# Will this change to a Trainium2 kernel pass its check?

The kernel runs 3 model parts in a row (vith, minicpm2, bitnet) on the 8 cores of one Trainium2 chip. It is written with Tile and Bass and kept as a source tree under src/, which a build step joins into one file. The check builds it, runs it in the instruction-level simulator with the race detector on, and compares the outputs with a reference. The source before the change passes.

## The change

~~~diff
--- a/src/bitnet/attention.py
+++ b/src/bitnet/attention.py
@@ -31,7 +31,7 @@
     for at, heads, b in pairs():
         nc.tensor.matmul(cols[:, heads, b], lhsT=kT[:, at, :], rhs=q[:, heads, b], start=True, stop=True)
     new = k.scratch((P, c.HEADS, SEQ), F32, "row32", 3)
-    nc.gpsimd.tensor_mul(by_group(new[:]), by_group(q), grouped(k.buf("b_turned")[:, c.HEADS :, :]))
+    nc.vector.tensor_mul(by_group(new[:]), by_group(q), grouped(k.buf("b_turned")[:, c.HEADS :, :]))
     flat = k.scratch((PAST, c.HEADS, SEQ), F32, "row32", 3)
     nc.vector.tensor_copy(flat[:], cols)
     rows = k.bank("sc", (HALF, 2, PAST + 1))
--- a/src/bitnet/plan.py
+++ b/src/bitnet/plan.py
@@ -22,8 +22,8 @@
     a.buf("b_wqkv", (P, c.TILES, Q_OWN + 2 * KV_OWN), BF16, "m_qkvA", "b_qkv")
     a.buf("b_wo", (P, c.TILES, Q_OWN), BF16, "m_ffnA2", "b_out")
     a.buf("b_wg", (P, c.TILES, FF_OWN), BF16, "m_ffnA2", "b_ffn")
-    a.buf("b_wu", (P, c.TILES, FF_OWN), BF16, "m_ffnB2", "b_ffn", over="m_wgu")
-    a.buf("b_wd", (c.FF_P, CORES, c.FF_TILES, Q_OWN), BF16, "m_ffnB", "end")
+    a.buf("b_wu", (P, c.TILES, FF_OWN), BF16, "m_ffnB2", "b_ffn", over="v_hidden")
+    a.buf("b_wd", (c.FF_P, CORES, c.FF_TILES, Q_OWN), BF16, "m_ffnB2", "end")
     a.buf("b_rope", (P, P), BF16, "start", "b_attn")
     a.buf("b_gm", (c.T, Q_OWN), BF16, "start", "b_out")
     a.buf("b_rms", (P, c.T), F32, "b_out", "b_ffn")
--- a/src/common/arena.py
+++ b/src/common/arena.py
@@ -42,7 +42,7 @@
         b = self.buffers[name] = Buffer(name, tuple(shape), dtype, self.at[first], self.at[last], over)
         if over:
             base = self.buffers[over]
-            assert base.last < b.first and b.bytes <= base.bytes, name
+            assert max(base.last, base.held) < b.first and b.bytes <= base.bytes, name
             base.held = b.last
     def solve(self):
         rng, best = random.Random(1), None
--- a/src/common/matmul.py
+++ b/src/common/matmul.py
@@ -3,8 +3,8 @@
     for i, (lhsT, rhs) in enumerate(pairs):
         inst = nc.tensor.matmul(out, lhsT=lhsT, rhs=rhs, start=i == 0, stop=i == last)
     return inst
-def keep_warm(k, n, ring="sc"):
-    out = k.bank(ring, (128, 512))
+def keep_warm(k, n):
+    out = k.bank("sc", (128, 512))
     for _ in range(n):
         k.nc.tensor.matmul(out, lhsT=k.buf("ident")[:], rhs=k.buf("warm")[:], start=True, stop=True)
 def fold(nc, out, ident, parts):
--- a/src/common/softmax.py
+++ b/src/common/softmax.py
@@ -1,6 +1,5 @@
 from dataclasses import dataclass
 from src.common.dims import ACT, ALU, AX, BF16, F32, P
-from src.common.matmul import keep_warm
 @dataclass
 class Item:
     t: int
@@ -38,7 +37,6 @@
             exponentials(k, it, rows[it.t].total(it.h))
         if it := at(i - 1):
             turn(k, it)
-        keep_warm(k, 1, "mm")
         if it := at(i - 2):
             rows[it.t].mix(it, values)
             if it.h == heads - 1:
--- a/src/minicpm2/plan.py
+++ b/src/minicpm2/plan.py
@@ -22,8 +22,8 @@
     a.buf("m_wqkv", (P, c.TILES, Q + 2 * K), BF16, "v_attn", "m_qkvB")
     for half in range(2):
         a.buf(f"m_wo{half}", (P, c.TILES // 2, c.D), BF16, "v_attn", "m_ffnA")
-    a.buf("m_wgu", (P, 2, c.TILES, c.FF_TILES * c.FF_P), BF16, "v_ffnA", "m_ffnB")
-    a.buf("m_wdown", (c.FF_P, c.FF_TILES, c.D), BF16, "v_ffnB", "m_ffnB2")
+    a.buf("m_wgu", (P, 2, c.TILES, c.FF_TILES * c.FF_P), BF16, "m_qkvA", "m_ffnB", over="v_hidden")
+    a.buf("m_wdown", (c.FF_P, c.FF_TILES, c.D), BF16, "v_ffnA", "m_ffnB2")
     a.buf("m_qA", (P, c.T), BF16, "m_qkvA", "m_qkvB")
     a.buf("m_qB", (c.HD, c.T), BF16, "m_qkvA", "m_qkvB")
     a.buf("m_kk", (P, c.T), BF16, "m_qkvA", "m_qkvB")
--- a/src/schedule.py
+++ b/src/schedule.py
@@ -7,7 +7,7 @@
 from src.bitnet import qkv as b_qkv
 from src.bitnet import rope as b_rope
 from src.common import consts, vectors
-from src.common.exchange import Wire, box
+from src.common.exchange import Wire
 from src.common.groups import A, B
 from src.common.matmul import keep_warm
 from src.common.order import gpsimd_behind
@@ -55,6 +55,7 @@
     b_rope.load(k)
     b_out_proj.load_gain(k)
     stream.issue(v_plan.LOADS)
+    v_plan.load_hidden(k, stream)
     consts.make(k)
     v_norm_in.load_own_rows(k, pid)
     stats = [v_norm_in.statistics(k, t) for t in A.range]
@@ -83,24 +84,23 @@
     warm = lambda times, n: (call(keep_warm, k, n) for _ in range(times))
     v_ffn.fold_bias(k)
     run(v_out_proj.project(k, A))
-    run(weave(v_out_proj.normalize(k, A), *spread(chain(*warm(3, 4)), 1, times=3)))
+    run(weave(v_out_proj.normalize(k, A), *spread(chain(*warm(3, 2)), 1, times=3)))
     run(v_out_proj.project(k, B))
-    run(weave(v_out_proj.normalize(k, B), *spread(chain(*warm(3, 4)), 1, times=3)))
+    run(weave(v_out_proj.normalize(k, B), *spread(chain(*warm(3, 2)), 1, times=3)))
     keep_warm(k, 6)
 def vith_to_minicpm2(k, stream):
     keys = b_cache.turn_keys(k)
-    m_plan.load_hidden(k, stream)
+    stream.issue(m_plan.DOWN_LOADS)
     run(weave(v_ffn.run(k, A), *spread(keys, 3, times=7)))
-    stream.issue(m_plan.DOWN_LOADS)
     first = chain(call(v_handover.finish, k, A), m_norm_in.run(k, A))
     run(weave(v_ffn.run(k, B), *spread(keys, 1, times=8), (6, first, 0)))
-    keep_warm(k, 8)
     stream.trickle(6)
+    m_plan.load_hidden(k, stream)
     stream.issue(b_plan.LOADS[:3])
+    keep_warm(k, 4)
     run(m_qkv.heads(k, A), call(v_handover.finish, k, B), m_norm_in.run(k, B))
     run(weave(m_attention.run(k, A), (3, v_handover.rows(k, A), 0)))
 def minicpm2_to_bitnet(k, stream):
-    keep_warm(k, 6)
     b_cache.load_values(k, stream)
     run(m_qkv.heads(k, B))
     run(m_out_proj.project(k, A))
@@ -108,11 +108,10 @@
     second, loads = m_out_proj.normalize(k, B), call(stream.issue, b_plan.LOADS[3:5])
     store = chain(call(gpsimd_behind, k, k.buf("m_x1B")[:, 0, :]), call(v_handover.store, k))
     run(weave(m_ffn.run(k, A), (3, chain(m_out_proj.project(k, B), loads, store), 0), *spread(second, 4)))
-    b_plan.load_down(k, stream)
     first = chain(call(m_handover.finish, k, A), b_norm_in.run(k))
-    ffn = [(6, first, 0), (8, m_handover.turn_rows(k, A), 0), (9, call(stream.issue, b_plan.LOADS[5:]), 0)]
-    ffn += [(9, call(b_norm_in.send_rows, k), 0)]
-    run(weave(m_ffn.run(k, B), *ffn))
+    loads = chain(call(stream.issue, b_plan.LOADS[5:]), call(b_plan.load_down, k, stream))
+    ffn = [(6, first, 0), (8, m_handover.turn_rows(k, A), 0), (9, loads, 0)]
+    run(weave(m_ffn.run(k, B), *ffn, (9, call(b_norm_in.send_rows, k), 0)))
 def bitnet(k):
     b_norm_in.in_order(k)
     b_qkv.run(k)
@@ -121,20 +120,19 @@
     m_handover.store(k, A)
     b_attention.run(k)
     b_attention.send(k)
-    keep_warm(k, 8)
-    m_handover.finish(k, B)
-    run(m_handover.turn_rows(k, B))
+    keep_warm(k, 4)
     b_out_proj.project(k)
     b_out_proj.send(k)
-    keep_warm(k, 16)
+    m_handover.finish(k, B)
+    keep_warm(k, 3)
     b_out_proj.turn(k)
     b_out_proj.inverse_rms(k)
-    m_handover.send_rows(k, B)
     b_ffn.up(k)
     b_ffn.send(k)
-    keep_warm(k, 22)
-    gpsimd_behind(k, box(k, "B1", 1))
+    run(m_handover.turn_rows(k, B))
+    m_handover.send_rows(k, B)
+    keep_warm(k, 8)
+    b_ffn.down(k)
     m_handover.store(k, B)
-    b_ffn.down(k)
     b_ffn.output(k, k.outs[2])
 
--- a/src/vith/ffn.py
+++ b/src/vith/ffn.py
@@ -3,9 +3,10 @@
 from src.common.exchange import box, scatter_tiles
 from src.common.groups import by_owner
 from src.common.matmul import accumulate
+from src.vith import plan
 from src.vith.config import C as c
 def fold_bias(k):
-    nc, w, n = k.nc, k.buf("v_wup"), c.FF_TILES
+    nc, w, n = k.nc, plan.w_up(k), c.FF_TILES
     b = k.scratch((P, c.TILES), BF16, "v_bm", 1)
     nc.vector.tensor_copy(b[:], vectors.cols(k, "vith_b_m"))
     acc = k.bank("st", (P, n))
@@ -14,15 +15,16 @@
     nc.vector.tensor_add(k.buf("v_bup")[:], acc, vectors.cols(k, "vith_b_up"))
 def up(k, g):
     nc, h, hid = k.nc, box(k, f"{g.name}0", CORES, c.TILES, g.mine), k.buf(f"v_hid{g.name}")
+    w_up = plan.w_up(k)
     for f in range(c.FF_TILES):
         acc = k.bank("mm", (P, g.tokens))
         cols = slice(f * P, (f + 1) * P)
-        accumulate(nc, acc, [(k.buf("v_wup")[:, i, cols], by_owner(h, i)) for i in range(c.TILES)])
+        accumulate(nc, acc, [(w_up[:, i, cols], by_owner(h, i)) for i in range(c.TILES)])
         nc.scalar.activation(hid[:, f, :], acc, ACT.Gelu_apprx_tanh, bias=k.buf("v_bup")[:, f : f + 1])
         yield
 def run(k, g):
     part = k.buf("v_part")
     yield from up(k, g)
-    yield from down.partial(k, c, k.buf(f"v_hid{g.name}"), k.buf("v_wdown"), part)
+    yield from down.partial(k, c, k.buf(f"v_hid{g.name}"), plan.w_down(k), part)
     scatter_tiles(k, box(k, f"{g.name}1", CORES, c.TILES, g.mine), part[:])
 
--- a/src/vith/plan.py
+++ b/src/vith/plan.py
@@ -22,8 +22,6 @@
 ]
 LOADS = [
     Load("v_wo", "vith_w_o", "(p k) n -> p k n"),
-    Load("v_wup", "vith_w_up"),
-    Load("v_wdown", "vith_w_down"),
 ]
 def plan(a):
     a.buf("v_x", (P, CHUNKS, c.D), BF16, "start", "v_qkv")
@@ -37,8 +35,7 @@
     for w in ("v_wq", "v_wk", "v_wv"):
         a.buf(w, (P, c.TILES, c.COLS), BF16, "start", "v_qkv")
     a.buf("v_wo", (P, c.TILES, c.D), BF16, "start", "v_out")
-    a.buf("v_wup", (P, c.TILES, c.FF_TILES * P), BF16, "start", "v_ffnB")
-    a.buf("v_wdown", (P, c.FF_TILES, c.D), BF16, "start", "v_ffnB")
+    a.buf("v_hidden", (P, 2, c.FF_TILES * c.D), BF16, "start", "v_ffnB")
     a.buf("v_qT", (c.HD, c.HEADS, c.T), BF16, "v_qkv", "v_attn")
     a.buf("v_kT", (c.HD, c.HEADS, c.T), BF16, "v_qkv", "v_attn")
     a.buf("v_v", (P, CHUNKS, c.COLS), BF16, "v_qkv", "v_attn")
@@ -53,4 +50,11 @@
         a.buf(f"v_h2{g.name}", (P, c.TILES, n), BF16, "v_out", ffn)
         a.buf(f"v_hid{g.name}", (P, c.FF_TILES, g.tokens), BF16, ffn, ffn)
         a.buf(f"v_rows{g.name}", (n, c.D), BF16, after, "m_qkvB")
+def w_up(k):
+    return k.buf("v_hidden")[:, 0, :].rearrange("p (k n) -> p k n", k=c.TILES)
+def w_down(k):
+    return k.buf("v_hidden")[:, 1, :].rearrange("p (k n) -> p k n", k=c.FF_TILES)
+def load_hidden(k, stream):
+    pairs = ((w_up(k), "vith_w_up"), (w_down(k), "vith_w_down"))
+    stream.fill(k.buf("v_hidden"), [(w, k.ins[n].rearrange("(k p) n -> p k n", p=P)) for w, n in pairs])
 
~~~

## Review

The change moves weight buffers in the arena, reorders loads and drops warm-up matmuls. What order do the phases from vith_middle on in src/schedule.py issue loads, sends and compute in?

~~~text
$ cat -n src/schedule.py | sed -n '76,142p'
76	def vith_middle(k, stream):
77	    b_cache.load_keys(k, stream)
78	    stream.issue(m_plan.LOADS)
79	    stream.trickle(3)
80	    for half in range(2):
81	        m_plan.load_out(k, stream, half)
82	    run(v_attention.run(k))
83	    warm = lambda times, n: (call(keep_warm, k, n) for _ in range(times))
84	    v_ffn.fold_bias(k)
85	    run(v_out_proj.project(k, A))
86	    run(weave(v_out_proj.normalize(k, A), *spread(chain(*warm(3, 4)), 1, times=3)))
87	    run(v_out_proj.project(k, B))
88	    run(weave(v_out_proj.normalize(k, B), *spread(chain(*warm(3, 4)), 1, times=3)))
89	    keep_warm(k, 6)
90	def vith_to_minicpm2(k, stream):
91	    keys = b_cache.turn_keys(k)
92	    m_plan.load_hidden(k, stream)
93	    run(weave(v_ffn.run(k, A), *spread(keys, 3, times=7)))
94	    stream.issue(m_plan.DOWN_LOADS)
95	    first = chain(call(v_handover.finish, k, A), m_norm_in.run(k, A))
96	    run(weave(v_ffn.run(k, B), *spread(keys, 1, times=8), (6, first, 0)))
97	    keep_warm(k, 8)
98	    stream.trickle(6)
99	    stream.issue(b_plan.LOADS[:3])
100	    run(m_qkv.heads(k, A), call(v_handover.finish, k, B), m_norm_in.run(k, B))
101	    run(weave(m_attention.run(k, A), (3, v_handover.rows(k, A), 0)))
102	def minicpm2_to_bitnet(k, stream):
103	    keep_warm(k, 6)
104	    b_cache.load_values(k, stream)
105	    run(m_qkv.heads(k, B))
106	    run(m_out_proj.project(k, A))
107	    run(weave(m_attention.run(k, B), *spread(m_out_proj.normalize(k, A), 1), (6, v_handover.rows(k, B), 0)))
108	    second, loads = m_out_proj.normalize(k, B), call(stream.issue, b_plan.LOADS[3:5])
109	    store = chain(call(gpsimd_behind, k, k.buf("m_x1B")[:, 0, :]), call(v_handover.store, k))
110	    run(weave(m_ffn.run(k, A), (3, chain(m_out_proj.project(k, B), loads, store), 0), *spread(second, 4)))
111	    b_plan.load_down(k, stream)
112	    first = chain(call(m_handover.finish, k, A), b_norm_in.run(k))
113	    ffn = [(6, first, 0), (8, m_handover.turn_rows(k, A), 0), (9, call(stream.issue, b_plan.LOADS[5:]), 0)]
114	    ffn += [(9, call(b_norm_in.send_rows, k), 0)]
115	    run(weave(m_ffn.run(k, B), *ffn))
116	def bitnet(k):
117	    b_norm_in.in_order(k)
118	    b_qkv.run(k)
119	    b_qkv.send(k)
120	    m_handover.send_rows(k, A)
121	    m_handover.store(k, A)
122	    b_attention.run(k)
123	    b_attention.send(k)
124	    keep_warm(k, 8)
125	    m_handover.finish(k, B)
126	    run(m_handover.turn_rows(k, B))
127	    b_out_proj.project(k)
128	    b_out_proj.send(k)
129	    keep_warm(k, 16)
130	    b_out_proj.turn(k)
131	    b_out_proj.inverse_rms(k)
132	    m_handover.send_rows(k, B)
133	    b_ffn.up(k)
134	    b_ffn.send(k)
135	    keep_warm(k, 22)
136	    gpsimd_behind(k, box(k, "B1", 1))
137	    m_handover.store(k, B)
138	    b_ffn.down(k)
139	    b_ffn.output(k, k.outs[2])
~~~

The change lays m_wgu over v_hidden and b_wu after it in the same bytes. How does src/common/arena.py place buffers, and what do the over argument and the held field do to the lifetimes?

~~~text
$ cat -n src/common/arena.py | sed -n '1,80p'
1	import random
2	from dataclasses import dataclass
3	from src.common.dims import P, size
4	LIMIT = 188 * 1024
5	GRAIN = 64
6	ORDERS = 600
7	@dataclass
8	class Buffer:
9	    name: str
10	    shape: tuple
11	    dtype: object
12	    first: int
13	    last: int
14	    over: str = ""
15	    offset: int = -1
16	    held: int = -1
17	    @property
18	    def bytes(self):
19	        n = size(self.dtype)
20	        for d in self.shape[1:]:
21	            n *= d
22	        return -(-n // GRAIN) * GRAIN
23	    def meets(self, other):
24	        return self.first <= max(other.last, other.held) and other.first <= max(self.last, self.held)
25	def fit(order):
26	    done, offsets = [], {}
27	    for b in order:
28	        at = 0
29	        for o in sorted((o for o in done if o.meets(b)), key=lambda o: offsets[o.name]):
30	            if offsets[o.name] - at >= b.bytes:
31	                break
32	            at = max(at, offsets[o.name] + o.bytes)
33	        offsets[b.name] = at
34	        done.append(b)
35	    return offsets
36	class Arena:
37	    def __init__(self, stages):
38	        self.at = {s: i for i, s in enumerate(stages)}
39	        self.buffers, self.tiles, self.pool = {}, {}, None
40	    def buf(self, name, shape, dtype, first, last, over=""):
41	        assert name not in self.buffers and shape[0] <= P, name
42	        b = self.buffers[name] = Buffer(name, tuple(shape), dtype, self.at[first], self.at[last], over)
43	        if over:
44	            base = self.buffers[over]
45	            assert base.last < b.first and b.bytes <= base.bytes, name
46	            base.held = b.last
47	    def solve(self):
48	        rng, best = random.Random(1), None
49	        for n in range(ORDERS):
50	            noise = {b.name: 1 + (0.6 * rng.random() if n else 0) for b in self.buffers.values()}
51	            order = sorted((b for b in self.buffers.values() if not b.over), key=lambda b: (-b.bytes * noise[b.name], b.first, b.name))
52	            offsets = fit(order)
53	            peak = max(offsets[b.name] + b.bytes for b in order)
54	            if best is None or peak < best[0]:
55	                best = (peak, offsets)
56	            if peak <= LIMIT:
57	                break
58	        self.peak = best[0]
59	        assert self.peak <= LIMIT, f"SBUF plan needs {self.peak} bytes"
60	        for b in self.buffers.values():
61	            b.offset = best[1][b.over or b.name]
62	    def open(self, pool):
63	        self.pool = pool
64	    def tile(self, name):
65	        if name not in self.tiles:
66	            b = self.buffers[name]
67	            self.tiles[name] = self.pool.tile(list(b.shape), b.dtype, name=name, tag=name, offset=b.offset)
68	        return self.tiles[name]
~~~

arena.py places only buffers without over, with a base held until the last phase of its overlay. The schedule lines showed b_plan.load_down at line 111 and b_plan.LOADS[5:] at line 113 of src/schedule.py, both reordered by the change. What does src/bitnet/plan.py put in LOADS, in which order, and how does load_down fill its tile?

~~~text
$ cat -n src/bitnet/plan.py | sed -n '1,75p'
1	from src.bitnet.config import C as c
2	from src.bitnet.config import FF_LAST, FF_OWN, KV, KV_OWN, PAIRS, PAST, Q_OWN, SEQ
3	from src.common.dims import BF16, CORES, F32, OWN, P
4	from src.common.stream import Load
5	ALL = ("core_a", "core_b", "hbm")
6	SHARDS = {f"bitnet_{n}": (None, ALL) for n in ("w_q", "w_k", "w_v", "w_o", "w_gate", "w_up", "w_down")}
7	SHARDS |= {f"bitnet_{n}": (ALL, None, None, None) for n in ("k_past", "v_past")}
8	SHARDS["bitnet_g_m"] = (ALL,)
9	VECTORS = [("bitnet_g_a", c.TILES, P)]
10	LOADS = [
11	    Load("b_wqkv", "bitnet_w_q", cols=(0, Q_OWN)),
12	    Load("b_wqkv", "bitnet_w_k", cols=(Q_OWN, Q_OWN + KV_OWN)),
13	    Load("b_wqkv", "bitnet_w_v", cols=(Q_OWN + KV_OWN, Q_OWN + 2 * KV_OWN)),
14	    Load("b_wo", "bitnet_w_o"),
15	    Load("b_wg", "bitnet_w_gate", "(p k) n -> p k n"),
16	    Load("b_wu", "bitnet_w_up", "(p k) n -> p k n"),
17	]
18	def plan(a):
19	    a.buf("b_kn", (P, PAIRS // 4, 4, c.HD), BF16, "v_attn", "v_ffnB")
20	    a.buf("b_kT", (P, PAIRS, PAST), BF16, "v_ffnA", "b_attn")
21	    a.buf("b_vn", (PAST, PAIRS, c.HD), BF16, "m_qkvB", "b_attn")
22	    a.buf("b_wqkv", (P, c.TILES, Q_OWN + 2 * KV_OWN), BF16, "m_qkvA", "b_qkv")
23	    a.buf("b_wo", (P, c.TILES, Q_OWN), BF16, "m_ffnA2", "b_out")
24	    a.buf("b_wg", (P, c.TILES, FF_OWN), BF16, "m_ffnA2", "b_ffn")
25	    a.buf("b_wu", (P, c.TILES, FF_OWN), BF16, "m_ffnB2", "b_ffn", over="m_wgu")
26	    a.buf("b_wd", (c.FF_P, CORES, c.FF_TILES, Q_OWN), BF16, "m_ffnB", "end")
27	    a.buf("b_rope", (P, P), BF16, "start", "b_attn")
28	    a.buf("b_gm", (c.T, Q_OWN), BF16, "start", "b_out")
29	    a.buf("b_rms", (P, c.T), F32, "b_out", "b_ffn")
30	    a.buf("b_rms_diag", (c.T, c.T), F32, "b_out", "b_ffn")
31	    a.buf("b_cs_row", (2, P), BF16, "start", "v_attn")
32	    a.buf("b_cs", (P, 2), F32, "start", "v_attn")
33	    a.buf("b_h", (P, c.TILES, OWN), BF16, "m_ffnB", "b_qkv")
34	    a.buf("b_hT", (P, c.TILES, c.T), BF16, "m_ffnB", "b_qkv")
35	    a.buf("b_qkv", (c.T, Q_OWN + 2 * KV_OWN), BF16, "m_ffnB", "b_attn")
36	    a.buf("b_cols", (P, c.HEADS + 2 * KV, SEQ), BF16, "b_attn", "b_attn")
37	    a.buf("b_turned", (P, c.HEADS + KV, SEQ), BF16, "b_attn", "b_attn")
38	    a.buf("b_mix", (P, c.HEADS, SEQ), BF16, "b_attn", "b_out")
39	    a.buf("b_mixT", (P, c.HEADS, c.T), BF16, "b_out", "b_out")
40	    a.buf("b_x1", (c.T, Q_OWN), F32, "b_out", "end")
41	    a.buf("b_x1h", (c.T, Q_OWN), BF16, "b_out", "b_ffn")
42	    a.buf("b_ssq", (c.T, 1), F32, "b_out", "b_ffn")
43	    a.buf("b_h2T", (P, c.TILES, c.T), BF16, "b_out", "b_ffn")
44	    a.buf("b_hid", (c.FF_P, c.FF_TILES, c.T), BF16, "b_ffn", "end")
45	    a.buf("b_y2", (c.T, Q_OWN), BF16, "end", "end")
46	def load_down(k, stream):
47	    tile, full = k.buf("b_wd"), c.FF_P * (c.FF_TILES - 1)
48	    rows = k.ins["bitnet_w_down"].rearrange("(r l) n -> r l n", r=CORES)
49	    copies = [(tile[:, :, f, :], rows[:, f * c.FF_P : (f + 1) * c.FF_P, :].rearrange("r p n -> p r n")) for f in range(c.FF_TILES - 1)]
50	    copies.append((tile[:FF_LAST, :, c.FF_TILES - 1, :], rows[:, full:, :].rearrange("r p n -> p r n")))
51	    stream.fill(tile, copies)
~~~

How does src/common/exchange.py order sends and arrivals, since the change moves m_handover.finish and send_rows of group B past other sends?

~~~text
$ cat -n src/common/exchange.py | sed -n '1,80p'
1	from dataclasses import dataclass
2	from src.common.dims import BF16, F32, P, WORLD
3	BOXES = {
4	    "A0": (P, 3072),
5	    "A1": (P, 3840),
6	    "B0": (P, 3072),
7	    "B1": (P, 3072),
8	    "X": (P, 320),
9	}
10	SUMS = "sums"
11	def plan(arena, first, last):
12	    for name, (p, cols) in BOXES.items():
13	        arena.buf(f"box_{name}", (p, cols), BF16, first, last)
14	    arena.buf(f"box_{SUMS}", (P, 8), F32, first, last)
15	@dataclass
16	class Move:
17	    out: object
18	    src: object
19	    how: dict
20	def gather(out, src, pattern):
21	    return Move(out, src, dict(repeat=pattern))
22	def scatter(out, src, pattern):
23	    return Move(out, src, dict(rearrange=pattern))
24	class Wire:
25	    def __init__(self, k, stack, sends, dram):
26	        self.dram = {name: k.nc.dram_tensor(name, list(shape), BF16) for name, shape in dram.items()}
27	        boxes = [k.buf(f"box_{name}")[:] for name in (*BOXES, SUMS)]
28	        whole = [t[tuple(slice(None) for _ in t.shape)] for t in self.dram.values()]
29	        self.cc = stack.enter_context(k.tc.collective(replica_groups=WORLD, shared_outs=[*boxes, *whole], sems=sends))
30	        self.sems = list(self.cc.sems)
31	    def take(self):
32	        return self.sems.pop(0)
33	    def send(self, *moves):
34	        sem, total = self.take(), 0
35	        for m in moves:
36	            total += self.cc.remote_dma_broadcast_einops(m.out, m.src, remote_sem=sem, **m.how)
37	        self.cc.wait_inc(sem, total, acquire=[m.out for m in moves])
38	def box(k, name, *dims):
39	    n, letters = 1, "abcd"[: len(dims)]
40	    for d in dims:
41	        n *= d
42	    v = k.buf(f"box_{name}")[:, :n]
43	    if len(dims) == 1:
44	        return v
45	    sizes = dict(zip(letters[:-1], dims))
46	    return v.rearrange(f"p ({' '.join(letters)}) -> p {' '.join(letters)}", **sizes)
47	def gather_tiles(k, out, src):
48	    flat = src.rearrange("p m t -> p (m t)")
49	    k.wire.send(gather(out.rearrange("p r m t -> p r (m t)"), flat, "R p f -> S p R f"))
50	def scatter_tiles(k, out, src):
51	    flat = lambda t: t.rearrange("p r m t -> p r (m t)")
52	    k.wire.send(scatter(flat(out), flat(src), "R p S f -> S p R f"))
53	def scatter_mix(k, out, src):
54	    k.wire.send(scatter(out, src, "R (S j) t n -> S (t j) R n"))
~~~

The schedule lines showed m_handover.finish, turn_rows, send_rows and store at lines 120 to 137 of src/schedule.py, which the change reorders. Which tiles does src/minicpm2/handover.py use in each of them?

~~~text
$ cat -n src/minicpm2/handover.py | sed -n '1,60p'
1	from src.common import down, output, transpose
2	from src.common.dims import CORES
3	from src.common.exchange import box
4	from src.common.residual import add_scaled
5	from src.minicpm2.config import C as c
6	def finish(k, g):
7	    acc = down.folded(k, box(k, f"{g.name}1", CORES, c.TILES, g.mine))
8	    add_scaled(k, k.buf(f"m_y{g.name}")[:], acc, c.Y_SCALE, k.buf(f"m_x1{g.name}")[:])
9	def turn_rows(k, g):
10	    yield from transpose.to_rows(k, k.buf(f"m_rows{g.name}"), k.buf(f"m_y{g.name}"))
11	def send_rows(k, g):
12	    output.send_rows(k, k.buf(f"m_rows{g.name}")[:, : c.D], g, "y1")
13	def store(k, g):
14	    output.store_rows(k, k.outs[1], g, "y1")
~~~

The schedule lines showed b_ffn.up, send, down and output at lines 133 to 139 of src/schedule.py around the removed gpsimd_behind. What does src/bitnet/ffn.py read and write, on which engines and in which banks?

~~~text
$ cat -n src/bitnet/ffn.py | sed -n '1,60p'
1	from src.bitnet import out_proj
2	from src.bitnet.config import C as c
3	from src.bitnet.config import FF_LAST, FF_OWN, Q_OWN
4	from src.common import root
5	from src.common.dims import ALU, CORES, F32
6	from src.common.exchange import box, gather
7	from src.common.matmul import accumulate
8	def tiles():
9	    return [(f * c.FF_P, min(c.FF_P, FF_OWN - f * c.FF_P)) for f in range(c.FF_TILES)]
10	def parts():
11	    return [(c.FF_P, slice(0, c.FF_TILES - 1)), (FF_LAST, slice(c.FF_TILES - 1, c.FF_TILES))]
12	def product(k, w):
13	    nc, h, acc = k.nc, k.buf("b_h2T"), k.bank("mm", (c.FF_P, c.FF_TILES, c.T))
14	    for f, (at, n) in enumerate(tiles()):
15	        accumulate(nc, acc[:n, f, :], [(k.buf(w)[:, m, at : at + n], h[:, m, :]) for m in range(c.TILES)])
16	    return acc
17	def up(k):
18	    nc, hid = k.nc, k.buf("b_hid")
19	    a, b = (k.scratch((c.FF_P, c.FF_TILES, c.T), F32, "row32", 3) for _ in range(2))
20	    gate = product(k, "b_wg")
21	    out_proj.spread_rms(k)
22	    factor = [(n, f, k.buf("b_rms")[:n, :].unsqueeze(1).broadcast_to([n, f.stop - f.start, c.T])) for n, f in parts()]
23	    for n, f, r in factor:
24	        nc.vector.scalar_tensor_tensor(a[:n, f, :], gate[:n, f, :], 0.0, r, ALU.max, ALU.mult)
25	        nc.scalar.square(a[:n, f, :], a[:n, f, :])
26	        nc.vector.tensor_mul(a[:n, f, :], a[:n, f, :], r)
27	    rise = product(k, "b_wu")
28	    for n, f, r in factor:
29	        nc.vector.tensor_mul(hid[:n, f, :], a[:n, f, :], rise[:n, f, :])
30	def send(k):
31	    moves, every = [], box(k, "B1", CORES, c.FF_TILES, c.T)
32	    for n, f in parts():
33	        flat = lambda t: t.rearrange("p f t -> p (f t)")
34	        out = every[:n, :, f, :].rearrange("p r f t -> p r (f t)")
35	        moves.append(gather(out, flat(k.buf("b_hid")[:n, f, :]), "R p f -> S p R f"))
36	    k.wire.send(*moves)
37	def down(k):
38	    hid, w, acc = box(k, "B1", CORES, c.FF_TILES, c.T), k.buf("b_wd"), k.bank("mm", (c.T, Q_OWN))
39	    pairs = [(hid[:n, r, f, :], w[:n, r, f, :]) for f, (_, n) in enumerate(tiles()) for r in range(CORES)]
40	    accumulate(k.nc, acc, pairs)
41	    k.nc.vector.tensor_add(k.buf("b_y2")[:], acc, k.buf("b_x1")[:])
42	def output(k, out):
43	    every = box(k, "B0", CORES, Q_OWN)[: c.T]
44	    k.nc.scalar.copy(every[:, 0, :], k.buf("b_y2")[:])
45	    root.send(k, [(lambda rank: every[:, rank, :], k.buf("b_y2")[:])], own=False)
46	    k.nc.sync.dma_start(out=out[:, :], in_=every.rearrange("p r n -> p (r n)"))
~~~

handover.py line 7 reads box B1 in finish and ffn.py lines 31 to 36 fill box B1 by b_ffn.send; the change moves finish of group B past b_out_proj.send. Which boxes and sends does src/bitnet/out_proj.py use?

~~~text
$ cat -n src/bitnet/out_proj.py | sed -n '1,75p'
1	from src.bitnet.config import C as c
2	from src.bitnet.config import Q_OWN, SEQ
3	from src.common import norms
4	from src.common.dims import ACT, ALU, AX, BF16, CORES, F32, P
5	from src.common.exchange import SUMS, box, gather
6	from src.common.matmul import accumulate
7	def load_gain(k):
8	    k.nc.sync.dma_start(out=k.buf("b_gm")[:], in_=k.ins["bitnet_g_m"].partition_broadcast(c.T))
9	def project(k):
10	    nc, mixT, x1 = k.nc, k.buf("b_mixT"), k.buf("b_x1")
11	    src = box(k, "A0", CORES, c.HEADS, SEQ).rearrange("p r h b -> p h r b")
12	    out = mixT[:].rearrange("p h (r b) -> p h r b", b=SEQ)
13	    half = c.HEADS // 2
14	    nc.vector.tensor_copy(out[:, :half], src[:, :half])
15	    nc.scalar.copy(out[:, half:], src[:, half:])
16	    acc = k.bank("mm", (c.T, Q_OWN))
17	    accumulate(nc, acc, [(mixT[:, h, :], k.buf("b_wo")[:, h, :]) for h in range(c.HEADS)])
18	    nc.vector.tensor_add(x1[:], acc, box(k, "X", Q_OWN)[: c.T])
19	    nc.vector.tensor_mul(k.buf("b_x1h")[:], x1[:], k.buf("b_gm")[:])
20	    sq = k.scratch((c.T, Q_OWN), F32, "row32", 3)
21	    nc.scalar.activation(sq[:], x1[:], ACT.Square, accum_out=k.buf("b_ssq")[:])
22	def send(k):
23	    rows = gather(box(k, "B0", CORES, Q_OWN)[: c.T], k.buf("b_x1h")[:], "R p n -> S p R n")
24	    sums = k.buf(f"box_{SUMS}")[: c.T, :].unsqueeze(2)
25	    k.wire.send(rows, gather(sums, k.buf("b_ssq")[:], "R p n -> S p R n"))
26	def turn(k):
27	    nc, rows, cols, step = k.nc, box(k, "B0", c.D)[: c.T, :], k.buf("b_h2T"), c.TILES // 4
28	    for n, a in enumerate(range(0, c.TILES, step)):
29	        ps = k.bank("sc", (P, step, c.T), BF16)
30	        for i in range(step):
31	            nc.tensor.transpose(ps[:, i, :], rows[:, a + i :: c.TILES], k.buf("ident")[: c.T, : c.T])
32	        k.copy(cols[:, a : a + step, :], ps)
33	def inverse_rms(k):
34	    nc = k.nc
35	    total = k.scratch((c.T, 1), F32, "b_r", 1)
36	    nc.vector.tensor_reduce(total[:], k.buf(f"box_{SUMS}")[: c.T, :], AX.X, ALU.add)
37	    r = norms.inverse_root(k, total[:], c.D, c.EPS)
38	    nc.vector.tensor_scalar_mul(k.buf("b_rms_diag")[:], k.buf("ident32")[: c.T, : c.T], r)
39	def spread_rms(k):
40	    out = k.bank("st", (P, c.T))
41	    k.nc.tensor.matmul(out, lhsT=k.buf("ones32")[: c.T, :], rhs=k.buf("b_rms_diag")[:], start=True, stop=True)
42	    k.nc.scalar.copy(k.buf("b_rms")[:], out)
~~~

exchange.py line 29 opens k.tc.collective with shared_outs, and line 36 sends with a remote semaphore. Which pages in docs/ describe how a sender is ordered after reads on the receiving cores?

~~~text
$ grep -rnE 'shared_outs|wait_inc|remote_dma_broadcast_einops|overwrit.*(send|remote|peer)|(send|remote|peer).*overwrit' docs
(library or docs, not printed)
~~~

The out_proj lines showed b_out_proj.send filling B0 and sums, while b_ffn.send fills B1, which finish of group B reads. What does down.folded in src/common/down.py do with the box?

~~~text
$ grep -rnE '.*' src/common/down.py
1:from src.common.dims import CORES, P
2:from src.common.matmul import accumulate, fold
3:PAIR = 2
4:def partial(k, cfg, hid, w, part):
5:    tokens = hid.shape[2]
6:    for a in range(0, cfg.TILES, PAIR):
7:        acc = k.bank("mm", (P, PAIR, tokens))
8:        for m in range(PAIR):
9:            cols = slice((a + m) * P, (a + m + 1) * P)
10:            accumulate(k.nc, acc[:, m, :], [(w[: cfg.FF_P, f, cols], hid[: cfg.FF_P, f, :]) for f in range(cfg.FF_TILES)])
11:        out = part[:, :, a : a + PAIR, :].rearrange("p s m t -> p m s t")
12:        k.copy(out, acc.rearrange("p m (s t) -> p m s t", s=CORES))
13:        yield
14:def folded(k, recv):
15:    tiles, mine = recv.shape[2], recv.shape[3]
16:    acc = k.bank("mm", (P, tiles, mine))
17:    fold(k.nc, acc.rearrange("p m t -> p (m t)"), k.buf("ident")[:], [recv[:, r, :, :].rearrange("p m t -> p (m t)") for r in range(CORES)])
18:    return acc
~~~

down.py line 17 shows that folded reads every slice of the box by fold. The earlier list showed shared_outs in docs/ 02-tile.md line 87, with the rule on other cores' writes. What do the dimension lines of the configs give for the bytes of m_wgu, b_wu and v_hidden?

~~~text
$ grep -rnE '^ +(D|TILES|FF_P|FF_TILES|HEADS|T|FF|COLS|HD)\b.*=|^(FF_OWN|Q_OWN|FF_LAST|KV_OWN|OWN|P|CORES|CHUNKS)\b.*=|FF_OWN =|FF_LAST|def FF|class C|C = ' src
src/minicpm2/config.py:2:C = Layer("minicpm2", T=512, D=1536, HEADS=3, HD=64, FF_P=120, FF_TILES=4, EPS=1e-6, SCALE=0.125, Y_SCALE=0.194)
src/common/dims.py:2:P = 128
src/common/dims.py:3:CORES = 8
src/common/dims.py:10:CHUNKS = 4
src/common/dims.py:11:OWN = 16
src/vith/config.py:2:C = Layer("vith", T=512, D=1280, HEADS=2, HD=80, FF_P=128, FF_TILES=5, EPS=1e-6, SCALE=0.111803399)
src/build.py:13:SRC = Path(__file__).resolve().parent
src/bitnet/config.py:3:C = Layer("bitnet", T=96, D=2560, HEADS=20, HD=128, FF_P=128, FF_TILES=4, EPS=1e-6, SCALE=0.088388348)
src/bitnet/config.py:10:Q_OWN, KV_OWN = C.D // CORES, KV * C.HD // CORES
src/bitnet/config.py:11:FF_OWN = 3456 // CORES
src/bitnet/config.py:12:FF_LAST = FF_OWN - 3 * C.FF_P
src/bitnet/plan.py:2:from src.bitnet.config import FF_LAST, FF_OWN, KV, KV_OWN, PAIRS, PAST, Q_OWN, SEQ
src/bitnet/plan.py:50:    copies.append((tile[:FF_LAST, :, c.FF_TILES - 1, :], rows[:, full:, :].rearrange("r p n -> p r n")))
src/bitnet/ffn.py:3:from src.bitnet.config import FF_LAST, FF_OWN, Q_OWN
src/bitnet/ffn.py:11:    return [(c.FF_P, slice(0, c.FF_TILES - 1)), (FF_LAST, slice(c.FF_TILES - 1, c.FF_TILES))]
~~~

The configs give 25600 bytes for v_hidden (2*5*1280*2) against 23040 for m_wgu (2*12*480*2), so the overlay fits. What does docs/ 02-tile.md say of tiles with offsets that overlap, and of other cores' writes?

~~~text
$ cat -n docs/trainium-docs/programming-models/02-tile.md | sed -n '46,92p'
(library or docs, not printed)
~~~

For tiles placed by offset, 02-tile.md line 48 makes the first write wait for the last use of tiles written before on the same bytes; line 87, on pool reuse, counts writes from other cores among the users that Tile does not see. From down.py line 17 and bitnet/ffn.py line 31, finish of group B and b_ffn.send meet in box B1. Does the check report that unordered access?

## Verdict

1. m_wgu and b_wu move onto v_hidden: 23040 (2*12*480*2) and 17280 (20*432*2) bytes fit 25600 (2*5*1280*2). Their loads follow the earlier users, and 02-tile.md line 48 adds the waits.
2. Weightiest: box B1. handover.py line 7 and down.py line 17 read B1 in finish of group B; bitnet/ffn.py lines 31 to 36 make each core write B1 on its peers.
3. Before, finish (schedule.py line 125) stood ahead of b_out_proj.send (line 128), so a peer that received those rows likely knew B1 was read.
4. Now finish follows that send, and the next send is b_ffn.send itself. out_proj.py lines 26 to 42 contain no send. A fast peer can overwrite B1 during the fold.
5. 02-tile.md line 87 does not say whether a send waits for readers on other cores, so that part stays open; box B1 points to a data race.

Forecast: data race.

## The check

~~~text
tile_stack_vith_minicpm2_bitnet.py: 48 modules, 1565 lines
E   concourse.bass_interp.WorkerRaceCondition: Worker process crashed during simulation: 1 (exit code 1), 3 (exit code 1), 4 (exit code 1), 5 (exit code 1), 6 (exit code 1), 7 (exit code 1), 8 (exit code 1)
E   Worker 1 raised bass_rust.RaceCondition: Multi-core race on box_B1_672: prior op issued by core 0, current op issued by core 7 (detected on core 0)
E   WRITE(box_B1_672) without proper synchronization with prior op READ(box_B1_672) which is core 0 PE instruction #3945, but this WRITE is only synchronized with core 0 PE instructions through #3929.
E   Prior Instruction I-4356 :  PE Matmult out=[dt.float32@mm_4348_set:[[512, 128], [1, 384]]] in=[dt.bfloat16@box_B1_672_set+2688:[[3072, 128], [1, 384]], dt.bfloat16@ident_232_set:[[128, 128], [1, 128]]] start_tensor_calc=False stop_tensor_calc=True tile_size=(128, 128) tile_position=(0, 0) ldweights=False  update:S[PE_88]+=8 layer=timed_kernel
E   Current Instruction I-4577 :  PL RemoteDMABroadcastHostgenTriggerAnt wait:S[DVE_88]>=241 out=[dt.bfloat16@box_B1_672_set:[[3072, 128], [384, 8], [1, 288]]] in=[dt.bfloat16@b_hid_4400_set:[[384, 128], [1, 288]]] contiguous_bytes=576 remote_sem=136 remote_sem_name=collective_22_88 local_sem_update=SyncUpdate(sync_type='semaphore', id=157, ant_name='DMAHOSTGEN1_88', update_mode='sem-add-imm', update_value=16, update_reg=None) src_stride_d=0 src_stride_i=262144 src_stride_j=0 dst_stride_s=768 dst_stride_i=262144 dst_stride_j=0 dim_i=128 dim_j=1 dst_shared=False cce=0 cce_dtype=0 replica_group_size=8 port_peer_only=False  layer=timed_kernel
E   Prior READ AP: PhysicalAccessPattern(ap=[[3072, 128], [1, 384]], offset=2688, dtype=dt.bfloat16, dynamic_ap_info=None, memref='box_B1_672', memsetref='box_B1_672_set', shape_register=None, bass_ap=None)
E   Current WRITE AP: PhysicalAccessPattern(ap=[[3072, 128], [1, 288]], offset=2688, dtype=dt.bfloat16, dynamic_ap_info=None, memref='box_B1_672', memsetref='box_B1_672_set', shape_register=None, bass_ap=None)
E   Shadow view of prior READ:1935
E   Shadow view of current WRITE:2776
E   Prior Instruction Traceback:
E     File "test_sim_stack_vith_minicpm2_bitnet.py", line 1161, in test_tile_stack_vith_minicpm2_bitnet
E       _rtest()
E     File "test_sim_stack_vith_minicpm2_bitnet.py", line 867, in test_tile_stack_vith_minicpm2_bitnet
E       _ret = tile_stack_vith_minicpm2_bitnet_kernel(tc, ins, outs)
E     File "src/main.py:30, in tile_stack_vith_minicpm2_bitnet_kernel
E       schedule__program(common_kernel__Kernel(tc, ins, outs, arena, banks, small), stack)
E     File "src/schedule.py:46, in schedule__program
E       schedule__bitnet(k)
E     File "src/schedule.py:126, in schedule__bitnet
E       minicpm2_handover__finish(k, common_groups__B)
E     File "src/minicpm2/handover.py:7, in minicpm2_handover__finish
E       acc = common_down__folded(k, common_exchange__box(k, f"{g.name}1", common_dims__CORES, minicpm2_config__C.TILES, g.mine))
E     File "src/common/down.py:17, in common_down__folded
E       common_matmul__fold(k.nc, acc.rearrange("p m t -> p (m t)"), k.buf("ident")[:], [recv[:, r, :, :].rearrange("p m t -> p (m t)") for r in range(common_dims__CORES)])
E     File "src/common/matmul.py:11, in common_matmul__fold
E       common_matmul__accumulate(nc, out, [(ident, p) for p in parts])
E     File "src/common/matmul.py:4, in common_matmul__accumulate
E       inst = nc.tensor.matmul(out, lhsT=lhsT, rhs=rhs, start=i == 0, stop=i == last)
E   Current Instruction Traceback:
E     File "test_sim_stack_vith_minicpm2_bitnet.py", line 1161, in test_tile_stack_vith_minicpm2_bitnet
E       _rtest()
E     File "test_sim_stack_vith_minicpm2_bitnet.py", line 867, in test_tile_stack_vith_minicpm2_bitnet
E       _ret = tile_stack_vith_minicpm2_bitnet_kernel(tc, ins, outs)
E     File "src/main.py:30, in tile_stack_vith_minicpm2_bitnet_kernel
E       schedule__program(common_kernel__Kernel(tc, ins, outs, arena, banks, small), stack)
E     File "src/schedule.py:46, in schedule__program
E       schedule__bitnet(k)
E     File "src/schedule.py:131, in schedule__bitnet
E       bitnet_ffn__send(k)
E     File "src/bitnet/ffn.py:36, in bitnet_ffn__send
...
E       trigger = self.tc.nc.gpsimd.remote_dma_broadcast_einops(
E     File "concourse/bass.py", line 830, in remote_dma_broadcast_einops
E   (The other workers' errors are in this exception's `raised`, and on stderr.)
1 failed
~~~

## Finding the cause

The run gave a RaceCondition on box_B1: the PE fold of finish on core 0 against the b_ffn.send write of core 7, seen by the detector. Which lines of lib/concourse/tile.py state what a send waits for under shared_outs?

~~~text
$ grep -rnE shared_outs lib/concourse/tile.py
(library or docs, not printed)
~~~

The traceback placed finish at line 126 and b_ffn.send at line 131 of the changed src/schedule.py. What stands between those two in the changed lines from minicpm2_to_bitnet to the end?

~~~text
$ cat -n src/schedule.py | sed -n '102,140p'
102	    run(weave(m_attention.run(k, A), (3, v_handover.rows(k, A), 0)))
103	def minicpm2_to_bitnet(k, stream):
104	    b_cache.load_values(k, stream)
105	    run(m_qkv.heads(k, B))
106	    run(m_out_proj.project(k, A))
107	    run(weave(m_attention.run(k, B), *spread(m_out_proj.normalize(k, A), 1), (6, v_handover.rows(k, B), 0)))
108	    second, loads = m_out_proj.normalize(k, B), call(stream.issue, b_plan.LOADS[3:5])
109	    store = chain(call(gpsimd_behind, k, k.buf("m_x1B")[:, 0, :]), call(v_handover.store, k))
110	    run(weave(m_ffn.run(k, A), (3, chain(m_out_proj.project(k, B), loads, store), 0), *spread(second, 4)))
111	    first = chain(call(m_handover.finish, k, A), b_norm_in.run(k))
112	    loads = chain(call(stream.issue, b_plan.LOADS[5:]), call(b_plan.load_down, k, stream))
113	    ffn = [(6, first, 0), (8, m_handover.turn_rows(k, A), 0), (9, loads, 0)]
114	    run(weave(m_ffn.run(k, B), *ffn, (9, call(b_norm_in.send_rows, k), 0)))
115	def bitnet(k):
116	    b_norm_in.in_order(k)
117	    b_qkv.run(k)
118	    b_qkv.send(k)
119	    m_handover.send_rows(k, A)
120	    m_handover.store(k, A)
121	    b_attention.run(k)
122	    b_attention.send(k)
123	    keep_warm(k, 4)
124	    b_out_proj.project(k)
125	    b_out_proj.send(k)
126	    m_handover.finish(k, B)
127	    keep_warm(k, 3)
128	    b_out_proj.turn(k)
129	    b_out_proj.inverse_rms(k)
130	    b_ffn.up(k)
131	    b_ffn.send(k)
132	    run(m_handover.turn_rows(k, B))
133	    m_handover.send_rows(k, B)
134	    keep_warm(k, 8)
135	    b_ffn.down(k)
136	    m_handover.store(k, B)
137	    b_ffn.output(k, k.outs[2])
~~~

The message names one prior read on core 0 and one writer on core 7. Does check.log show the same box for the other workers, or any second kind of fault?

~~~text
$ grep -rnE 'Multi-core race|RaceCondition|SemaphoreRace|potentially conflicting|uninitialized|only synchronized' check.log
32:bass_rust.RaceCondition: Multi-core race on box_B1_672: prior op issued by core 7, current op issued by core 4 (detected on core 7)
102:bass_rust.RaceCondition: Multi-core race on box_B1_672: prior op issued by core 4, current op issued by core 7 (detected on core 4)
172:bass_rust.RaceCondition: Multi-core race on box_B1_672: prior op issued by core 3, current op issued by core 7 (detected on core 3)
242:bass_rust.RaceCondition: Multi-core race on box_B1_672: prior op issued by core 5, current op issued by core 7 (detected on core 5)
312:bass_rust.RaceCondition: Multi-core race on box_B1_672: prior op issued by core 6, current op issued by core 7 (detected on core 6)
382:bass_rust.RaceCondition: Multi-core race on box_B1_672: prior op issued by core 0, current op issued by core 7 (detected on core 0)
452:bass_rust.RaceCondition: Multi-core race on box_B1_672: prior op issued by core 2, current op issued by core 7 (detected on core 2)
520:E   concourse.bass_interp.WorkerRaceCondition: Worker process crashed during simulation: 1 (exit code 1), 3 (exit code 1), 4 (exit code 1), 5 (exit code 1), 6 (exit code 1), 7 (exit code 1), 8 (exit code 1)
521:E   Worker 1 raised bass_rust.RaceCondition: Multi-core race on box_B1_672: prior op issued by core 0, current op issued by core 7 (detected on core 0)
522:E   WRITE(box_B1_672) without proper synchronization with prior op READ(box_B1_672) which is core 0 PE instruction #3945, but this WRITE is only synchronized with core 0 PE instructions through #3929.
~~~

Each Multi-core race line in the listing names box_B1; PE and #3929 stand in line 522, for core 0. The listing shows no second kind of fault. The list for shared_outs pointed to lines 692, 969 and 2329 of tile.py. What do lines 955 to 1000 of tile.py say a send waits for?

~~~text
$ cat -n lib/concourse/tile.py | sed -n '955,1000p'
(library or docs, not printed)
~~~

The lines around 969 of lib/concourse/tile.py are the docstring of a send, and line 2329 belongs to the signature of the function that allocates the collective. What do lines 2338 to 2415 say on reuse of shared_outs?

~~~text
$ cat -n lib/concourse/tile.py | sed -n '2338,2415p'
(library or docs, not printed)
~~~

The changed schedule lines show finish of group B behind the send at schedule.py line 125. Does src/common/residual.py write anything else than m_yB in finish, since the fix is to place finish ahead of that send?

~~~text
$ cat -n src/common/residual.py | sed -n '1,25p'
1	from src.common import transpose
2	from src.common.dims import ALU, P
3	from src.common.matmul import accumulate
4	STEP = 3
5	def project(k, cfg, mix, weights, mixT, x, out):
6	    n_in = mix.shape[1] // P
7	    transpose.to_columns(k, mixT, mix, n_in, strided=True)
8	    yield
9	    w = [b[:, i, :] for b in weights for i in range(n_in // len(weights))]
10	    acc = k.bank("mm", (P, cfg.TILES, mix.shape[0]))
11	    for m in range(cfg.TILES):
12	        cols = slice(m * P, (m + 1) * P)
13	        accumulate(k.nc, acc[:, m, :], [(w[i][:, cols], mixT[:, i, :]) for i in range(n_in)])
14	        if m % STEP == STEP - 1:
15	            yield
16	    add_scaled(k, out, acc, cfg.Y_SCALE, x)
17	def add_scaled(k, out, y, scale, x):
18	    if scale == 1.0:
19	        k.nc.vector.tensor_add(out, y, x)
20	    else:
21	        k.nc.vector.scalar_tensor_tensor(out, y, scale, x, ALU.mult, ALU.add)
~~~

residual.py lines 17 to 21 write only the out argument with one nc.vector operation, and the tile.py lines read state no wait of a send for readers of other boxes. Does the kernel pass once finish of group B stands ahead of b_out_proj.project again, with turn_rows still late?

The message names a write into box_B1 by b_ffn.send (src/schedule.py line 131, src/bitnet/ffn.py line 36) on core 7, against the PE fold that reads box B1 on core 0 in m_handover.finish of group B (line 126). The write is synchronized with core 0's PE through #3929, the read is #3945. The change moved finish from before b_out_proj.project to after b_out_proj.send (line 125). The rows and sums of that send are what a peer receives before its b_ffn.send. They used to depend on PE work issued after the fold; now the fold comes after them, and lines 127 to 130 hold no further send that reports it. So a peer can overwrite B1 before the fold has read it.

~~~diff
--- a/src/schedule.py
+++ b/src/schedule.py
@@ -121,9 +121,9 @@
     b_attention.run(k)
     b_attention.send(k)
     keep_warm(k, 4)
+    m_handover.finish(k, B)
     b_out_proj.project(k)
     b_out_proj.send(k)
-    m_handover.finish(k, B)
     keep_warm(k, 3)
     b_out_proj.turn(k)
     b_out_proj.inverse_rms(k)
~~~

The race on box_B1 should be gone, because the fold precedes the matmuls of b_out_proj.project on PE and the send waits for their result. The kernel likely passes; a later fault that the race hid, for instance around the b_wd load, remains possible.

~~~text
tile_stack_vith_minicpm2_bitnet.py: 48 modules, 1565 lines
Relative error of output 0 in the simulator: 3.509e-03
Relative error of output 1 in the simulator: 3.940e-03
Relative error of output 2 in the simulator: 6.534e-03
1 passed
~~~

The fix was run again with one part left out at a time (lines of the changed kernel):
- src/schedule.py:124: needed; without it: E   AssertionError: Releasing unallocated Tile BassTileRelease(name='I-5670', opcode='TileRelease', engine=EngineType.SP, debug=OpDebugInfo(op_name=None, tensorizer_id=None, filename='
- src/schedule.py:126: needed; without it: E   concourse.bass_interp.WorkerRaceCondition: Worker process crashed during simulation: 1 (exit code 1), 3 (exit code 1), 4 (exit code 1), 5 (exit code 1), 6 (exit code 1), 7 (exit code 1)

## Why

The change moved m_handover.finish of group B in src/schedule.py from before b_out_proj.project to after b_out_proj.send. finish reads box B1 by matmuls on PE (src/common/down.py line 17), each core's b_ffn.send writes B1 on its peers (src/bitnet/ffn.py line 36), and in the failing order no send stands between the two. The detector raised RaceCondition on box_B1: core 7's write was synchronized with core 0's PE instructions through #3929, but the read was #3945. With finish back before b_out_proj.project and the other changes kept, the check passed. That run put finish ahead of both project and send, so it does not isolate which placement is needed. In these runs, the kernel passed with the fold of B1 issued before b_out_proj.project and b_out_proj.send, and raced with it issued after that send.

Read before the verdict: src/schedule.py:76-142, src/common/arena.py:1-80, src/bitnet/plan.py:1-75, src/common/exchange.py:1-80, src/minicpm2/handover.py:1-60, src/bitnet/ffn.py:1-60, src/bitnet/out_proj.py:1-75, docs/trainium-docs/programming-models/02-tile.md:46-92.
